# Will this change to a Trainium2 kernel pass its check?

The kernel runs 3 model parts in a row (aimv2, helium, llama1b) on the 8 cores of one Trainium2 chip. It is written with Tile and Bass and kept as a source tree under src/, which a build step joins into one file. The check builds it, runs it in the instruction-level simulator with the race detector on, and compares the outputs with a reference. The source before the change passes.

## The change

~~~diff
--- a/src/aimv2/close.py
+++ b/src/aimv2/close.py
@@ -1,6 +1,6 @@
 from concourse import mybir
 from src.aimv2 import config, output
-from src.common import consts, pe
+from src.common import consts, evac, pe
 ALU = mybir.AluOpType
 ACT = mybir.ActivationFunctionType
 def reduce(nc, A, L, R, h, p):
@@ -30,10 +30,11 @@
                                     start=True, stop=True)
         n[c] = bank, L.pe.up(last)
     for c, (bank, at) in n.items():
-        L.pe.hold(nc.vector, at)
-        at = L.dve.up(nc.vector.tensor_copy(out=A[f"a_rows{h}"][:, 0, c * 512:(c + 1) * 512], in_=A.f32(bank)[0:32, :]))
-        R.free(bank, L.dve)
-    L.dve.hold(nc.vector, at)
+        L.pe.hold(nc.vector if c else nc.scalar, at)
+        evac.copy(nc, L, "dve" if c else "act", A[f"a_rows{h}"][:, 0, c * 512:(c + 1) * 512], A.f32(bank)[0:32, :])
+        R.free(bank, L.dve if c else L.act)
+    L.act.hold(nc.vector, L.act.n)
+    L.dve.hold(nc.vector, L.dve.n)
     L.dve.up(nc.vector.tensor_copy(out=A[f"a_rows{h}"][:, 1, :], in_=A[f"a_rows{h}"][:, 0, :]))
-    L.dve.last(A[f"a_rows{h}"])
+    L.ends(A, act=f"a_rows{h}", dve=f"a_rows{h}")
 
--- a/src/aimv2/stages.py
+++ b/src/aimv2/stages.py
@@ -5,7 +5,6 @@
 from src.common import norms, pe
 from src.helium import angles, fold
 from src.helium import loads as h_loads
-from src.llama1b import cache
 from src.llama1b import loads as l_loads
 def attention(K):
     with K.section("aimv2_attention") as (nc, A, L, W, R):
@@ -31,8 +30,7 @@
             s = projection.project(nc, A, L, R, g, n)
             if g == 0:
                 L.pe.hold(nc.sync, A.ready["a_mixS", 0][1])
-                for name in ("q", "k"):
-                    h_loads.raw(nc, A, W, K.ins, name)
+                h_loads.raw(nc, A, W, K.ins, "q")
         pe.warm(nc, A, L, 2)
         n = projection.factor(nc, A, L, R, A["a_sq"], A["a_rs"][:, :], s, 1024, config.EPS)
         for h in range(2):
@@ -55,8 +53,6 @@
         hidden.down(nc, A, L, R, h, p, 0)
         if h == 0:
             fold.chunks(nc, A, L, W, "k", range(4 * p, 4 * p + 4))
-        else:
-            cache.pairs(nc, A, L, W, "K", p)
         L.ends(A, pe=f"a_wd a_hid{h}")
     send(K, h, p)
 def first_up(K):
@@ -65,8 +61,8 @@
             hidden.up(nc, A, L, R, h, m)
             if m == 1:
                 L.pe.hold(nc.sync, L.pe.n)
-                h_loads.raw(nc, A, W, K.ins, "v")
-                h_loads.output(nc, A, W, K.ins)
+                for name in ("k", "v"):
+                    h_loads.raw(nc, A, W, K.ins, name)
         L.ends(A, pe="a_wg a_wu a_hmT0 a_hmT1", act="a_sil0 a_sil1", dve="a_sil1 a_hid1")
 def second_up(K):
     with K.section("aimv2_up1") as (nc, A, L, W, R):
@@ -74,13 +70,17 @@
             hidden.up(nc, A, L, R, 1, m)
             if m == 1:
                 L.pe.hold(nc.sync, L.pe.n)
-                l_loads.cache(nc, A, W, K.ins, "K")
+                h_loads.output(nc, A, W, K.ins)
             fold.chunks(nc, A, L, W, "v", range(4 * m - 4, 4 * m))
         nc.scalar.preload_act_table_set(norms.TABLES)
         for p in range(2):
             s = closing.reduce(nc, A, L, R, 0, p)
         pe.warm(nc, A, L, 2)
         closing.norm(nc, A, L, R, 0, s)
+        L.dve.hold(nc.sync, L.dve.n)
+        l_loads.side(nc, A, W, K.ins, "v")
+        l_loads.side(nc, A, W, K.ins, "k")
+        l_loads.weights(nc, A, W, K.ins)
         L.ends(A, pe="a_wg a_wu a_hmT1 a_rp00 a_rp01 a_sq0 ones consts", act="a_sil1 a_y0 a_sq0 a_rs0 eps",
                dve="a_y0 a_rs0 a_x1")
     K.X.move(K.A["a_uT0"][:, :, :, :], K.A["a_u0"][:, :, :], repeat="R p k t -> S p R k t")
@@ -89,8 +89,7 @@
         for p in range(2):
             s = closing.reduce(nc, A, L, R, 1, p)
         L.pe.hold(nc.sync, L.pe.n)
-        l_loads.side(nc, A, W, K.ins, "v")
-        l_loads.side(nc, A, W, K.ins, "k")
+        l_loads.cache(nc, A, W, K.ins, "K")
         closing.norm(nc, A, L, R, 1, s)
         L.ends(A, pe="a_rp10 a_rp11 a_sq1 ones consts", act="a_y1 a_sq1 a_rs1 eps", dve="a_y1 a_rs1 a_x1")
     K.X.move(K.A["a_uT1"][:, :, :, :], K.A["a_u1"][:, :, :], repeat="R p k t -> S p R k t")
--- a/src/common/layout.py
+++ b/src/common/layout.py
@@ -1,14 +1,12 @@
 REGIONS = (
-    (("a_x", "a_hs", "a_hT", "a_wq", "a_wk", "a_wv", "a_qT", "a_kT", "a_v", "a_p", "a_pT", "a_mixT"),
-     ("a_yp00", "a_yp01", "a_yp10", "a_yp11", "a_sil0", "a_sil1", "a_hid0", "a_hid1", "l_K2", "l_V", "l_w")),
-    (("a_wo",),
-     ("l_KT", "l_wo")),
+    (("a_x", "a_hs", "a_hT", "a_wq", "a_wk", "a_wv", "a_qT", "a_kT", "a_v", "a_mixT"),
+     ("a_sil0", "a_sil1", "a_hid0", "a_hid1", "l_K2", "l_V", "l_w")),
+    (("a_p",), ("a_yp00", "a_yp01"), ("a_rows0",)),
+    (("a_pT",), ("a_yp10", "a_yp11"), ("a_rows1",)),
+    (("a_wo",), ("l_KT", "l_wo")),
     (("h_wq", "h_wk", "h_wv"),
      ("h_qb", "h_t2", "h_qr", "h_p0", "h_p1", "h_p2", "l_wk", "l_pT", "l_dg", "l_vx", "l_M", "l_kn", "l_a", "l_b")),
-    (("l_K",),
-     ("h_pT0", "h_pT1", "h_pT2", "l_p", "a_rows0")),
-    (("a_wg", "a_wu", "a_wd"),
-     ("l_V2", "l_yp", "l_qk", "l_v", "a_rows1"),
-     ("l_y2",)),
+    (("l_K",), ("h_pT0", "h_pT1", "h_pT2", "l_p")),
+    (("a_wg", "a_wu", "a_wd"), ("l_V2", "l_yp", "l_qk", "l_v"), ("l_y2",)),
 )
 
--- a/src/helium/stages.py
+++ b/src/helium/stages.py
@@ -30,7 +30,7 @@
     with K.section("helium_scout") as (nc, A, L, W, R):
         projection.scout(nc, A, L, R)
         L.pe.hold(nc.sync, L.pe.n)
-        l_loads.weights(nc, A, W, K.ins)
+        l_loads.cache(nc, A, W, K.ins, "V")
     K.X.move(K.A["h_x3A"][:, :, :, :], K.A["h_x3"][:, :, :], repeat="R p n t -> S p R n t")
 def output(K, i):
     with K.section(f"helium_output{i}") as (nc, A, L, W, R):
--- a/src/llama1b/stages.py
+++ b/src/llama1b/stages.py
@@ -8,9 +8,13 @@
 def constants(K):
     with K.section("llama1b_constants") as (nc, A, L, W, R):
         cache.constants(nc, A, L)
-def keys(K, pairs):
+def pairs(K):
+    with K.section("llama1b_pairs") as (nc, A, L, W, R):
+        for c in range(2):
+            cache.pairs(nc, A, L, W, "K", c)
+def keys(K, which):
     with K.section("llama1b_keys") as (nc, A, L, W, R):
-        for a in pairs:
+        for a in which:
             cache.turn(nc, A, L, R, a, "dve" if a % 2 else "act", 0)
 def values(K):
     with K.section("llama1b_values") as (nc, A, L, W, R):
@@ -25,7 +29,6 @@
     with K.section("llama1b_gain") as (nc, A, L, W, R):
         projections.gain(nc, A, L)
         L.dve.hold(nc.sync, 1)
-        loads.cache(nc, A, W, K.ins, "V")
         loads.output(nc, A, W, K.ins)
 def project(K):
     with K.section("llama1b_project") as (nc, A, L, W, R):
--- a/src/schedule.py
+++ b/src/schedule.py
@@ -17,41 +17,44 @@
         aimv2.second_up(K)
         aimv2.down(K, 1, 0)
         aimv2.down(K, 1, 1)
+        aimv2.rows(K, 0)
         helium.project(K, 0)
         helium.turn(K, 0)
         aimv2.close(K)
         helium.weights(K, 0)
-        llama.keys(K, range(0, 4))
-        aimv2.rows(K, 0)
         helium.mix(K, 0)
         llama.merge(K)
-        llama.keys(K, range(4, 8))
+        llama.pairs(K)
         aimv2.rows(K, 1)
+        llama.keys(K, range(0, 4))
         helium.scout(K)
         helium.send(K, 0)
         helium.project(K, 1)
         llama.gain(K)
         helium.turn(K, 1)
+        llama.project(K)
         aimv2.result(K, 0)
         aimv2.result(K, 1)
-        llama.project(K)
+        llama.keys(K, range(4, 8))
         helium.weights(K, 1)
+        llama.weights(K)
         helium.weights(K, 2)
-        llama.weights(K)
         helium.mix(K, 1)
         llama.values(K)
         llama.mix(K)
         helium.mix(K, 2)
+        store(K, outs[0][:, :].rearrange("(i p) n -> p i n", p=128), K.A["a_y0A"][:, :, :])
         llama.output(K)
         for i in range(3):
             helium.output(K, i)
+            if i:
+                store_block(K, outs, i - 1)
         llama.total(K)
-        results(K, outs)
-def results(K, outs):
-    nc, A = K.nc, K.A
+        store_block(K, outs, 2)
+        store(K, outs[2][:, :], K.A["l_y2"][:, :])
+def store(K, out, src):
     with K.tc.If(K.pid == 0):
-        nc.sync.dma_start(out=outs[0][:, :].rearrange("(i p) n -> p i n", p=128), in_=A["a_y0A"][:, :, :])
-        for i in range(3):
-            nc.sync.dma_start(out=outs[1][i * 128:(i + 1) * 128, :], in_=A[f"h_y1A{i}"][:, :, :].rearrange("p r n -> p (r n)"))
-        nc.sync.dma_start(out=outs[2][:, :], in_=A["l_y2"][:, :])
+        K.nc.sync.dma_start(out=out, in_=src)
+def store_block(K, outs, i):
+    store(K, outs[1][i * 128:(i + 1) * 128, :], K.A[f"h_y1A{i}"][:, :, :].rearrange("p r n -> p (r n)"))
 
~~~

## Review

The diff rewrites REGIONS in src/common/layout.py, moves a_p, a_pT, a_yp and a_rows tiles into new regions, and shifts the loads of l_K and l_V. This search starts from the name REGIONS: which code turns these tuples into addresses and guards?

~~~text
$ grep -rnE 'REGIONS|class |def |^from .*layout' src/common
src/common/kit.py:6:class Kit:
src/common/kit.py:7:    def __init__(self, tc, ins, tables):
src/common/kit.py:16:    def exchanges(self):
src/common/kit.py:21:    def warm(self, count):
src/common/kit.py:25:    def section(self, name):
src/common/arena.py:1:from src.common import layout
src/common/arena.py:4:def width(shape, dtype):
src/common/arena.py:9:class Arena:
src/common/arena.py:10:    def __init__(self, nc):
src/common/arena.py:13:    def place(self, name, shape, dtype=BF):
src/common/arena.py:18:    def plan(self, *tables):
src/common/arena.py:20:        for generations in layout.REGIONS:
src/common/arena.py:30:    def __getitem__(self, name):
src/common/arena.py:32:    def f32(self, b):
src/common/arena.py:34:    def bf16(self, b):
src/common/stream.py:1:class Stream:
src/common/stream.py:2:    def __init__(self, nc, A, lanes):
src/common/stream.py:5:    def open(self):
src/common/stream.py:8:    def load(self, name, src, part=None, key=None, queue=None):
src/common/stream.py:18:    def hold(self, engine, *keys):
src/common/lanes.py:2:class Lane:
src/common/lanes.py:3:    def __init__(self, home, name):
src/common/lanes.py:5:    def up(self, ins, by=1):
src/common/lanes.py:9:    def hold(self, engine, n):
src/common/lanes.py:13:    def last(self, *tensors):
src/common/lanes.py:15:class Lanes:
src/common/lanes.py:16:    def __init__(self, tc, loads):
src/common/lanes.py:20:    def ends(self, A, **names):
src/common/lanes.py:24:    def section(self, name):
src/common/evac.py:3:def copy(nc, L, on, out, in_, scale=1.0):
src/common/consts.py:12:def table():
src/common/consts.py:15:    def at(name):
src/common/consts.py:29:def get(arena, name, rows=128):
src/common/layout.py:1:REGIONS = (
src/common/ring.py:1:class Ring:
src/common/ring.py:2:    def __init__(self, A, banks):
src/common/ring.py:4:    def open(self):
src/common/ring.py:6:    def take(self, engine):
src/common/ring.py:13:    def free(self, bank, lane):
src/common/exchange.py:6:class Exchange:
(55 lines in all)
~~~

The search showed that REGIONS is read at line 20 of src/common/arena.py, inside Arena.plan. This read asks how plan places the generations of a region, whether overlapping tiles get any dependency, and what place does with names outside REGIONS.

~~~text
$ cat -n src/common/arena.py | sed -n '1,40p'
1	from src.common import layout
2	from src.common.dtypes import BF, F32
3	BASE = 16512
4	def width(shape, dtype):
5	    n = 2 if dtype == BF else 4
6	    for s in shape[1:]:
7	        n *= s
8	    return (n + 31) // 32 * 32
9	class Arena:
10	    def __init__(self, nc):
11	        self.nc, self.end, self.t, self.ready = nc, BASE, {}, {}
12	        self.banks = [nc.alloc_psum_tensor(f"bank{i}", (128, 512), F32) for i in range(8)]
13	    def place(self, name, shape, dtype=BF):
14	        t = self.nc.alloc_sbuf_tensor_at(name, tuple(shape), dtype, offset=self.end)
15	        self.end += width(shape, dtype)
16	        self.t[name] = t
17	        return t
18	    def plan(self, *tables):
19	        todo = {name: (shape, dtype) for table in tables for name, shape, dtype in table}
20	        for generations in layout.REGIONS:
21	            start = top = self.end
22	            for names in generations:
23	                self.end = start
24	                for name in names:
25	                    self.place(name, *todo.pop(name))
26	                top = max(top, self.end)
27	            self.end = top
28	        for name, (shape, dtype) in todo.items():
29	            self.place(name, shape, dtype)
30	    def __getitem__(self, name):
31	        return self.t[name]
32	    def f32(self, b):
33	        return self.banks[b][:, :]
34	    def bf16(self, b):
35	        return self.banks[b][:, :].bitcast(BF)
~~~

Arena.plan starts every generation of a region at the same offset and adds no guard there, so generations alias. From L.ends in the diff, listed at line 20 of src/common/lanes.py: how do sections, lanes and ends order accesses between sections?

~~~text
$ grep -rnE . src/common/lanes.py
1:from contextlib import contextmanager
2:class Lane:
3:    def __init__(self, home, name):
4:        self.home, self.sem, self.n, self.seen = home, home.tc.alloc_semaphore(name), 0, {}
5:    def up(self, ins, by=1):
6:        ins.then_inc(self.sem, by)
7:        self.n += by
8:        return self.n
9:    def hold(self, engine, n):
10:        if n > self.seen.get(engine.engine, 0):
11:            engine.wait_ge(self.sem, n)
12:            self.seen[engine.engine] = n
13:    def last(self, *tensors):
14:        self.home.done.setdefault((self.sem, self.n), []).extend(t[:] for t in tensors)
15:class Lanes:
16:    def __init__(self, tc, loads):
17:        self.tc, self.done = tc, None
18:        self.pe, self.act, self.dve, self.pool = (Lane(self, n) for n in ("pe", "act", "dve", "pool"))
19:        self.loads = [Lane(self, f"load{i}") for i in range(loads)]
20:    def ends(self, A, **names):
21:        for lane, text in names.items():
22:            getattr(self, lane).last(*(A[name] for name in text.split()))
23:    @contextmanager
24:    def section(self, name):
25:        lanes = [self.pe, self.act, self.dve, self.pool, *self.loads]
26:        for lane in lanes:
27:            lane.n, lane.seen = 0, {}
28:        self.done = {}
29:        with self.tc.tile_critical(name=name, done=self.done):
30:            yield
31:            for lane in lanes:
32:                if lane.n:
33:                    self.done.setdefault((lane.sem, lane.n), [])
34:        self.done = None
~~~

Arena.plan gives aliasing. The diff passes W to h_loads.raw and l_loads.cache, and src/common/stream.py holds the class Stream with load and hold: on which queue and semaphore does each load run, and what waits for it?

~~~text
$ grep -rnE . src/common/stream.py
1:class Stream:
2:    def __init__(self, nc, A, lanes):
3:        self.nc, self.A, self.lanes = nc, A, lanes
4:        self.at, self.ticket, self.past = 0, {}, set()
5:    def open(self):
6:        self.past |= set(self.ticket)
7:        self.ticket = {}
8:    def load(self, name, src, part=None, key=None, queue=None):
9:        engine = queue or self.nc.sync
10:        lane = self.lanes.loads[self.at % len(self.lanes.loads)]
11:        self.at += 1
12:        if lane.n:
13:            lane.hold(engine, lane.n)
14:        dst = self.A[name][:] if part is None else part
15:        lane.up(engine.dma_start(out=dst, in_=src), 16)
16:        self.ticket[key or name] = (lane, lane.n)
17:        lane.last(self.A[name])
18:    def hold(self, engine, *keys):
19:        for key in keys:
20:            assert key in self.ticket or key in self.past, key
21:            if key in self.ticket:
22:                lane, n = self.ticket[key]
23:                lane.hold(engine, n)
~~~

Lane counts restart per section, and the done map hands tensors to Tile. Stream.load waits on the lane it reuses when that lane already counts a load in the section. Hazards named: l_K aliases h_pT0 to h_pT2 while pairs now follows helium.weights(K, 0); a_rows0 aliases a_p; l_wk aliases h_wv. Which lines read or write l_K and h_pT?

~~~text
$ grep -rnE 'h_pT|l_K\b|"l_\{|f"l_|l_p\b|"h_pT|l_wk|l_K2|def pairs|\.pairs\(' src
src/aimv2/stages.py:59:            cache.pairs(nc, A, L, W, "K", p)
src/common/layout.py:3:     ("a_yp00", "a_yp01", "a_yp10", "a_yp11", "a_sil0", "a_sil1", "a_hid0", "a_hid1", "l_K2", "l_V", "l_w")),
src/common/layout.py:7:     ("h_qb", "h_t2", "h_qr", "h_p0", "h_p1", "h_p2", "l_wk", "l_pT", "l_dg", "l_vx", "l_M", "l_kn", "l_a", "l_b")),
src/common/layout.py:8:    (("l_K",),
src/common/layout.py:9:     ("h_pT0", "h_pT1", "h_pT2", "l_p", "a_rows0")),
src/llama1b/stages.py:18:            cache.pairs(nc, A, L, W, "V", c)
src/llama1b/mix.py:6:    n = L.pe.up(pe.turn(nc, [out[:, j * 64:(j + 1) * 64] for j in range(4)], [A["l_p"][:, j * 128:(j + 1) * 128] for j in range(4)],
src/llama1b/mix.py:29:    L.pe.last(A["l_p"], A["l_V2"], A["l_pT"], A["l_vx"], A["l_dg"], A["consts"])
src/llama1b/config.py:6:    ("l_w", (128, 16, 384), BF), ("l_wk", (128, 16, 64), BF), ("l_wv", (128, 16, 64), BF), ("l_wo", (128, 2, 2048), BF),
src/llama1b/config.py:8:    ("l_K", (128, 16, 4, 64), BF), ("l_V", (128, 16, 4, 64), BF), ("l_K2", (128, 8, 4, 2, 64), BF), ("l_V2", (128, 8, 4, 2, 64), BF),
src/llama1b/config.py:12:    ("l_vx", (64, 2, 64), BF), ("l_stat", (64, 8), F32), ("l_p", (64, 512), BF), ("l_pT", (128, 4, 64), BF),
src/llama1b/cache.py:16:def pairs(nc, A, L, W, which, c):
src/llama1b/cache.py:19:    n = L.dve.up(nc.vector.tensor_copy(out=A[f"l_{which}2"][:, 4 * c:4 * c + 4, :, :, :].rearrange("p a j two e -> p a two j e"), in_=src))
src/llama1b/cache.py:20:    L.dve.last(A["l_" + which], A[f"l_{which}2"])
src/llama1b/cache.py:27:                        [A["l_K2"][:, a, j, :, :].rearrange("p two e -> p (two e)") for j in range(4)], consts.get(A, "ident")))
src/llama1b/cache.py:33:    L.pe.last(A["l_K2"], A["consts"])
src/llama1b/scores.py:16:    st, p, s, sn = A["l_stat"], A["l_p"], A.f32(old)[0:64, :], A.f32(new)[0:64, 0:1]
src/llama1b/scores.py:34:    L.act.last(A["l_p"], A["l_stat"])
src/llama1b/scores.py:35:    L.dve.last(A["l_p"], A["l_stat"], A["l_dg"], A["consts"])
src/helium/stages.py:22:        L.ends(A, pe=f"h_p{i} h_v h_pT{i} consts", act=f"h_pT{i}", dve=f"h_pT{i}")
src/helium/config.py:15:    TENSORS += [(f"h_stat{_i}", (128, 3, 2), F32), (f"h_p{_i}", (128, 2, _n), BF), (f"h_pT{_i}", (128, _i + 1, 2, 128), BF),
src/helium/attend.py:36:    m, out = 2 * (i + 1), A[f"h_pT{i}"][:, :, :, :].rearrange("p j h t -> p (j h t)")
src/helium/attend.py:51:    n = L.pe.up(pe.group(nc, out, ((A["h_v"][:, j, :], A[f"h_pT{i}"][:, j, :, :]) for j in range(i + 1))))
~~~

Stream.load issues on nc.sync unless a queue is given and marks the loaded tile in done. The diff's schedule places helium.weights(K, 0) before llama.pairs(K), and src/helium/stages.py is in the diff: what do helium turn, weights and mix run and mark at their ends?

~~~text
$ cat -n src/helium/stages.py | sed -n '1,50p'
1	from src.helium import attend as attention
2	from src.helium import output as projection
3	from src.helium import qkv, rope
4	from src.llama1b import loads as l_loads
5	def project(K, p):
6	    with K.section(f"helium_qkv{p}") as (nc, A, L, W, R):
7	        for first in (0, 2):
8	            qkv.pair(nc, A, L, R, p, first, "dve" if first else "act")
9	        L.ends(A, pe=f"a_uT{p} h_fq h_fk h_fv", act="h_qb", dve="h_qb")
10	def turn(K, p):
11	    with K.section(f"helium_rope{p}") as (nc, A, L, W, R):
12	        rope.turn(nc, A, L, R, p, (0, 0))
13	        qkv.values(nc, A, L, R, p, 0)
14	        L.ends(A, pe="h_qb consts", act="h_v", dve="h_qb h_t2 h_qr h_csT")
15	def weights(K, i):
16	    with K.section(f"helium_weights{i}") as (nc, A, L, W, R):
17	        attention.weights(nc, A, L, R, i, attention.scores(nc, A, L, R, i, 0))
18	        L.ends(A, pe="h_qr consts", act=f"h_p{i} h_stat{i}", dve=f"h_p{i} h_stat{i}")
19	def mix(K, i):
20	    with K.section(f"helium_mix{i}") as (nc, A, L, W, R):
21	        attention.mix(nc, A, L, R, i, attention.turn(nc, A, L, R, i, 0), i == 0)
22	        L.ends(A, pe=f"h_p{i} h_v h_pT{i} consts", act=f"h_pT{i}", dve=f"h_pT{i}")
23	    if i == 0:
24	        K.X.move(K.A["h_scoutA"][:, :, :, :], K.A["h_scout"][:, :, :], repeat="R p h t -> S p R h t")
25	    else:
26	        send(K, i)
27	def send(K, i):
28	    K.X.move(K.A[f"h_mixA{i}"][:, :, :, :], K.A[f"h_mix{i}"][:, :, :], repeat="R p h t -> S p R h t")
29	def scout(K):
30	    with K.section("helium_scout") as (nc, A, L, W, R):
31	        projection.scout(nc, A, L, R)
32	        L.pe.hold(nc.sync, L.pe.n)
33	        l_loads.weights(nc, A, W, K.ins)
34	    K.X.move(K.A["h_x3A"][:, :, :, :], K.A["h_x3"][:, :, :], repeat="R p n t -> S p R n t")
35	def output(K, i):
36	    with K.section(f"helium_output{i}") as (nc, A, L, W, R):
37	        projection.block(nc, A, L, R, i)
38	    y1 = K.A[f"h_y1A{i}"]
39	    K.X.to_first(y1[:, :, :], lambda r: [(y1[:, r, :], K.A[f"h_y1{i}"][:, :])])
~~~

helium mix calls attention.turn and ends h_pT0 on PE, ACT and DVE, and lines 8 and 9 of layout.py put l_K and h_pT0 at one offset. From line 36 of src/helium/attend.py: which engine writes h_pT0 in mix(K, 0), what does it cover, and does it wait for a reader of l_K?

~~~text
$ cat -n src/helium/attend.py | sed -n '8,62p'
8	    n, tok, out = (i + 1) * 128, slice(i * 128, (i + 1) * 128), []
9	    for h in range(2):
10	        bank = R.take(nc.tensor)
11	        s = A.f32(bank)
12	        nc.tensor.matmul(s[:, 0:n], A["h_qr"][:, 1 + h, tok], A["h_qr"][:, 0, 0:n], start=True, stop=False)
13	        last = nc.tensor.matmul(s[:, tok], consts.get(A, "ident"), consts.get(A, "mask"), start=False, stop=True)
14	        out.append((bank, L.pe.up(last)))
15	    return out
16	def weights(nc, A, L, R, i, banks):
17	    n, st, e = (i + 1) * 128, A[f"h_stat{i}"], []
18	    for h, (bank, at) in enumerate(banks):
19	        s = A.f32(bank)[:, 0:n]
20	        L.pe.hold(nc.vector, at)
21	        m = L.dve.up(nc.vector.tensor_reduce(out=st[:, 0, h:h + 1], in_=s, axis=X, op=ALU.max, negate=True))
22	        L.dve.last(A.banks[bank])
23	        L.dve.hold(nc.scalar, m)
24	        e.append(L.act.up(nc.scalar.activation(out=A[f"h_p{i}"][:, h, :], in_=s, func=ACT.Exp, bias=st[:, 0, h:h + 1],
25	                                               accum_out=st[:, 1, h:h + 1])))
26	        R.free(bank, L.act)
27	    L.act.hold(nc.vector, e[1])
28	    r = L.dve.up(nc.vector.reciprocal(out=st[:, 2, :], in_=st[:, 1, :]))
29	    L.dve.hold(nc.vector, r)
30	    for h in range(2):
31	        p = A[f"h_p{i}"][:, h, :]
32	        n = L.dve.up(nc.vector.tensor_scalar(out=p, in0=p, scalar1=st[:, 2, h:h + 1], scalar2=None, op0=ALU.mult))
33	    return n
34	def turn(nc, A, L, R, i, at):
35	    L.dve.hold(nc.tensor, at)
36	    m, out = 2 * (i + 1), A[f"h_pT{i}"][:, :, :, :].rearrange("p j h t -> p (j h t)")
37	    for a in range(0, m, 4):
38	        blocks, bank = range(a, min(a + 4, m)), R.take(nc.tensor)
39	        n = L.pe.up(pe.turn(nc, [A.f32(bank)[:, (c - a) * 128:(c - a + 1) * 128] for c in blocks],
40	                            [A[f"h_p{i}"][:, c % 2, (c // 2) * 128:(c // 2) * 128 + 128] for c in blocks], consts.get(A, "ident")))
41	        on = "dve" if a else "act"
42	        L.pe.hold(nc.vector if a else nc.scalar, n)
43	        evac.copy(nc, L, on, out[:, a * 128:blocks[-1] * 128 + 128], A.f32(bank)[:, 0:len(blocks) * 128])
44	        R.free(bank, L.dve if a else L.act)
45	    return L.act.n, L.dve.n
46	def mix(nc, A, L, R, i, at, scout):
47	    L.act.hold(nc.tensor, at[0])
48	    L.dve.hold(nc.tensor, at[1])
49	    bank = R.take(nc.tensor)
50	    out = A.f32(bank)[:, 0:256].rearrange("p (h t) -> p h t", h=2)
51	    n = L.pe.up(pe.group(nc, out, ((A["h_v"][:, j, :], A[f"h_pT{i}"][:, j, :, :]) for j in range(i + 1))))
52	    L.pe.hold(nc.vector, n)
53	    if scout:
54	        L.dve.up(nc.vector.tensor_copy(out=A["h_scout"][:, :, :], in_=out[:, :, 1:32:2]))
55	        L.dve.last(A["h_scout"])
56	    L.dve.up(nc.vector.tensor_copy(out=A[f"h_mix{i}"][:, :, :], in_=out))
57	    R.free(bank, L.dve)
58	    L.dve.last(A[f"h_mix{i}"])
~~~

The pairs code sits at line 16 of src/llama1b/cache.py and marks l_K and l_K2 on DVE at line 20. The diff calls it after helium.mix(K, 0): which slice of l_K does pairs c read, and what wait does it take for the load?

~~~text
$ cat -n src/llama1b/cache.py | sed -n '1,36p'
1	from src.common import consts, evac, pe
2	def constants(nc, A, L):
3	    L.pool.up(nc.gpsimd.memset(A["l_Q"][:, :], 0.0))
4	    L.pool.up(nc.gpsimd.memset(A["l_ones"][:, :], 1.0))
5	    L.pool.last(A["l_Q"], A["l_ones"])
6	def angles(nc, A, L, W):
7	    W.hold(nc.gpsimd, ("l_cs", 0), ("l_cs", 1))
8	    for c in range(2):
9	        L.pool.up(nc.gpsimd.tensor_copy(out=A["l_cos"][:, c, :], in_=A["l_cs"][:, 0, :]))
10	        L.pool.up(nc.gpsimd.tensor_scalar_mul(A["l_sin"][:, c, :], A["l_cs"][:, 1, :], 1.0 if c else -1.0))
11	    L.pool.last(A["l_cs"], A["l_cos"], A["l_sin"])
12	def merge(nc, A, L, which):
13	    at = 256 if which == "k" else 320
14	    evac.copy(nc, L, "act", A["l_w"][:, :, at:at + 64], A["l_w" + which][:, :, :])
15	    L.act.last(A["l_w"], A["l_w" + which])
16	def pairs(nc, A, L, W, which, c):
17	    W.hold(nc.vector, ("l_" + which, c))
18	    src = A["l_" + which][:, 8 * c:8 * c + 8, :, :].rearrange("p (a two) j e -> p a two j e", two=2)
19	    n = L.dve.up(nc.vector.tensor_copy(out=A[f"l_{which}2"][:, 4 * c:4 * c + 4, :, :, :].rearrange("p a j two e -> p a two j e"), in_=src))
20	    L.dve.last(A["l_" + which], A[f"l_{which}2"])
21	    return n
22	def turn(nc, A, L, R, a, on, at):
23	    L.dve.hold(nc.tensor, at)
24	    bank = R.take(nc.tensor)
25	    out = A.f32(bank)
26	    n = L.pe.up(pe.turn(nc, [out[:, j * 128:(j + 1) * 128] for j in range(4)],
27	                        [A["l_K2"][:, a, j, :, :].rearrange("p two e -> p (two e)") for j in range(4)], consts.get(A, "ident")))
28	    lane = L.dve if on == "dve" else L.act
29	    L.pe.hold(nc.vector if on == "dve" else nc.scalar, n)
30	    evac.copy(nc, L, on, A["l_KT"][:, a, :], out)
31	    R.free(bank, lane)
32	    lane.last(A["l_KT"])
33	    L.pe.last(A["l_K2"], A["consts"])
~~~

The l_K bytes are the open hazard, and its answer depends on how Tile treats two tensors at one address in tile_critical, which src/common/lanes.py calls with done. Which files in docs/ and lines define tile_critical and track overlap, release or stale owners of SBUF bytes?

~~~text
$ grep -rnE 'tile_critical|stale|overlap|uninit|overwritten|another tensor' docs
(library or docs, not printed)
~~~

Since h_pT0 is written by scalar copy and cache.pairs later reads l_K on vector, the kind of failure matters: where in lib/ is a read of overwritten or unwritten SBUF reported?

~~~text
$ grep -rnE '(stale|uninit|[Oo]verlap|clobber|overwrit|another tensor|unwritten|not been written|never written|owner).*(read|[Ee]rror|SBUF|sbuf|tensor)|def tile_critical' lib/concourse
(library or docs, not printed)
~~~

The library search is to settle how the failure is reported. The l_K load moves, by the last hunk of src/aimv2/stages.py, into the section that reduces half 1: does its wait or section end put the load before helium.mix(K, 0), and does anything else reload l_K?

~~~text
$ cat -n src/aimv2/stages.py | sed -n '46,104p'
46	        fold.chunks(nc, A, L, W, "q", range(8))
47	        L.ends(A, dve="h_g2 h_g")
48	        angles.turn(nc, A, L, R)
49	        pe.warm(nc, A, L, 16)
50	def send(K, h, p):
51	    K.X.move(K.A[f"a_rp{h}{p}"][:, :, :, :], K.A[f"a_yp{h}{p}"][:, :, :, :].rearrange("p s k t -> p (s k t)"),
52	             rearrange="R p (S k t) -> S p R k t", sizes=dict(R=8, S=8, k=4, t=32))
53	def down(K, h, p):
54	    with K.section(f"aimv2_down{h}{p}") as (nc, A, L, W, R):
55	        hidden.down(nc, A, L, R, h, p, 0)
56	        if h == 0:
57	            fold.chunks(nc, A, L, W, "k", range(4 * p, 4 * p + 4))
58	        else:
59	            cache.pairs(nc, A, L, W, "K", p)
60	        L.ends(A, pe=f"a_wd a_hid{h}")
61	    send(K, h, p)
62	def first_up(K):
63	    with K.section("aimv2_up0") as (nc, A, L, W, R):
64	        for h, m in ((0, 0), (0, 1), (0, 2), (1, 0)):
65	            hidden.up(nc, A, L, R, h, m)
66	            if m == 1:
67	                L.pe.hold(nc.sync, L.pe.n)
68	                h_loads.raw(nc, A, W, K.ins, "v")
69	                h_loads.output(nc, A, W, K.ins)
70	        L.ends(A, pe="a_wg a_wu a_hmT0 a_hmT1", act="a_sil0 a_sil1", dve="a_sil1 a_hid1")
71	def second_up(K):
72	    with K.section("aimv2_up1") as (nc, A, L, W, R):
73	        for m in (1, 2):
74	            hidden.up(nc, A, L, R, 1, m)
75	            if m == 1:
76	                L.pe.hold(nc.sync, L.pe.n)
77	                l_loads.cache(nc, A, W, K.ins, "K")
78	            fold.chunks(nc, A, L, W, "v", range(4 * m - 4, 4 * m))
79	        nc.scalar.preload_act_table_set(norms.TABLES)
80	        for p in range(2):
81	            s = closing.reduce(nc, A, L, R, 0, p)
82	        pe.warm(nc, A, L, 2)
83	        closing.norm(nc, A, L, R, 0, s)
84	        L.ends(A, pe="a_wg a_wu a_hmT1 a_rp00 a_rp01 a_sq0 ones consts", act="a_sil1 a_y0 a_sq0 a_rs0 eps",
85	               dve="a_y0 a_rs0 a_x1")
86	    K.X.move(K.A["a_uT0"][:, :, :, :], K.A["a_u0"][:, :, :], repeat="R p k t -> S p R k t")
87	def close(K):
88	    with K.section("aimv2_close") as (nc, A, L, W, R):
89	        for p in range(2):
90	            s = closing.reduce(nc, A, L, R, 1, p)
91	        L.pe.hold(nc.sync, L.pe.n)
92	        l_loads.side(nc, A, W, K.ins, "v")
93	        l_loads.side(nc, A, W, K.ins, "k")
94	        closing.norm(nc, A, L, R, 1, s)
95	        L.ends(A, pe="a_rp10 a_rp11 a_sq1 ones consts", act="a_y1 a_sq1 a_rs1 eps", dve="a_y1 a_rs1 a_x1")
96	    K.X.move(K.A["a_uT1"][:, :, :, :], K.A["a_u1"][:, :, :], repeat="R p k t -> S p R k t")
97	def rows(K, h):
98	    with K.section(f"aimv2_rows{h}") as (nc, A, L, W, R):
99	        closing.rows(nc, A, L, R, h)
100	        L.ends(A, pe=f"a_y{h} consts")
101	    if h == 0:
102	        K.X.move(K.A["h_x20"][:, 0, :], K.A["a_rows0"][16:32, :, :].rearrange("t c n -> t (c n)"), rearrange="R t (S n) -> S (R t) n",
103	                 sizes=dict(S=8))
104	    else:
~~~

lib/concourse/bass_interp_rust.pyi:461-463 says that by default a read of unwritten bytes, or of bytes last written through another tensor, raises, and that this is turned off for runs that do not test data values. Close issues the new l_K load. Open: side and weights loads now follow fold.chunks of h_wv: which lines define these loads, fold.chunks, and evac.copy's lane?

~~~text
$ grep -rnE 'W\.load\(|def (cache|side|weights|raw|chunks|copy)\(|f"h_(w|f)|A\["h_(w|f)[a-z]*"\]|lane\.up|on == |W\.hold\(' src
src/aimv2/norm.py:6:    W.hold(nc.vector, ("a_g2", 0), ("a_g2", 1))
src/aimv2/norm.py:11:    W.hold(nc.scalar, ("a_x", i))
src/aimv2/norm.py:18:    W.hold(nc.tensor, "ident")
src/aimv2/output.py:7:    W.hold(nc.tensor, *(("a_xr", i) for i in range(4)))
src/aimv2/loads.py:7:    W.load("consts", table[:, ident], part=A["consts"][:, ident], key="ident", queue=nc.scalar)
src/aimv2/loads.py:9:        W.load("a_x", x[i * 128:(i + 1) * 128, :], part=A["a_x"][:, i, :], key=("a_x", i))
src/aimv2/loads.py:11:        W.load("a_g2", ins[g][:].rearrange("(p k) -> p k", k=8), part=A["a_g2"][:, c, :], key=("a_g2", c), queue=nc.scalar)
src/aimv2/loads.py:13:        W.load("a_w" + name, interleaved(ins["aimv2_w_" + name]))
src/aimv2/loads.py:17:        W.load("a_wo", ins["aimv2_w_o"][:, cols].rearrange("(h p) n -> p h n", p=128), part=A["a_wo"][:, :, cols], key=("a_wo", c))
src/aimv2/loads.py:21:        W.load("a_xr", x[bass.ds(pid * 16 + 128 * i, 16), :], part=A["a_xr"][i * 16:(i + 1) * 16, :], key=("a_xr", i))
src/aimv2/loads.py:25:            W.load(to, interleaved(ins["aimv2_w_" + name])[:, c::2, :], part=A[to][:, c::2, :], key=(to, c))
src/aimv2/loads.py:27:    W.load("consts", table[:, rest], part=A["consts"][:, rest], key="consts")
src/aimv2/loads.py:31:        W.load("a_wd", down[0:256, cols].rearrange("(m p) n -> p m n", p=128), part=A["a_wd"][:, 0:2, cols], key=("a_wd", c, 0))
src/aimv2/loads.py:32:        W.load("a_wd", down[256:352, cols], part=A["a_wd"][0:96, 2, cols], key=("a_wd", c, 1))
src/aimv2/attend.py:21:    engine, lane = (nc.vector, L.dve) if on == "dve" else (nc.scalar, L.act)
src/aimv2/qkv.py:11:        W.hold(nc.tensor, "a_w" + name)
src/aimv2/qkv.py:17:    engine, lane = (nc.vector, L.dve) if on == "dve" else (nc.scalar, L.act)
src/common/stream.py:15:        lane.up(engine.dma_start(out=dst, in_=src), 16)
src/common/evac.py:3:def copy(nc, L, on, out, in_, scale=1.0):
src/common/evac.py:4:    if on == "act":
src/llama1b/stages.py:36:def weights(K):
src/llama1b/cache.py:7:    W.hold(nc.gpsimd, ("l_cs", 0), ("l_cs", 1))
src/llama1b/cache.py:17:    W.hold(nc.vector, ("l_" + which, c))
src/llama1b/cache.py:28:    lane = L.dve if on == "dve" else L.act
src/llama1b/cache.py:29:    L.pe.hold(nc.vector if on == "dve" else nc.scalar, n)
src/llama1b/scores.py:15:def weights(nc, A, L, R, new, old, at):
src/llama1b/loads.py:2:    W.load("l_g", ins["llama1b_g_a"][:].rearrange("(r q n) -> q r n", r=8, n=2), part=A["l_g"][:, :].rearrange("q (r n) -> q r n", n=2))
src/llama1b/loads.py:4:        W.load("l_cs", ins[name][0:1, :].to_broadcast((16, 32)), part=A["l_cs"][:, c, :], key=("l_cs", c))
src/llama1b/loads.py:5:def cache(nc, A, W, ins, which):
src/llama1b/loads.py:9:        W.load("l_" + which, src[:, part, :, :], part=A["l_" + which][:, part, :, :], key=("l_" + which, c))
src/llama1b/loads.py:10:def weights(nc, A, W, ins):
src/llama1b/loads.py:12:        W.load("l_w", ins["llama1b_w_q"][:, :].rearrange("(r q n) m -> q n r m", r=8, n=2)[:, n, :, :], part=A["l_w"][:, n::2, 0:256], key=("l_w", n))
src/llama1b/loads.py:13:def side(nc, A, W, ins, which):
src/llama1b/loads.py:14:    W.load("l_w" + which, ins["llama1b_w_" + which][:, :].rearrange("(r q n) m -> q r (n m)", r=8, n=2),
src/llama1b/loads.py:20:        W.load("l_wo", w[:, :, cols], part=A["l_wo"][:, :, cols], key=("l_wo", c))
src/helium/stages.py:15:def weights(K, i):
src/helium/angles.py:3:    W.hold(nc.gpsimd, ("h_cs", 0), ("h_cs", 1))
src/helium/output.py:8:        pairs = [(A["h_wo"][:, j, n::2], A["h_scoutA"][:, j // 2, j % 2, :]) for j in range(16)]
src/helium/output.py:15:    L.pe.last(A["h_wo"], A["h_scoutA"], A["h_x20"], A["consts"])
src/helium/output.py:19:    n = L.pe.up(pe.group(nc, out, ((A[f"h_mixA{i}"][:, j // 2, j % 2, :], A["h_wo"][:, j, :]) for j in range(16))))
(52 lines in all)
~~~

Closed by src/llama1b/loads.py:9-14: cache loads l_K, side loads l_wk or l_wv, weights loads l_w. Those lines did not show fold.chunks, its engine or the body of evac.copy, so l_wk over h_wk and h_wv in second_up stays open. The l_K hazard is closed as firing. The verdict asks: does the check report the read of l_K after h_pT0 as a bad read?

## Verdict

1. The change moves the l_K load from second_up to close (src/aimv2/stages.py) and cache.pairs on "K" from aimv2.down(K, 1, p) to llama.pairs, after helium.mix(K, 0).
2. arena.py:20-27 starts each generation of a region at one offset, with no guard. Layout keeps l_K and h_pT0 as first tiles of two generations, so they share their first byte.
3. Before, pairs ended in aimv2.down(K, 1, 1), ahead of helium.mix(K, 0), so l_K was dead when h_pT0 was written.
4. Now close loads l_K, and helium.mix(K, 0) runs attention.turn, where attend.py:36-43 writes all of h_pT0. Its shape is (128, 1, 2, 128) in BF: 1 * 2 * 128 * 2 = 512 bytes per partition. An l_K block [:, 0, :, :] is 4 * 64 * 2 = 512 bytes.
5. llama.pairs with c = 0 reads l_K[:, 0:8] (cache.py:18-19). The hold at line 17 emits a wait only for a load of its own section (stream.py:5-7 and 18-23), and no line read reloads l_K in between. Block 0 then holds h_pT0. An order between these accesses restores no bytes.
6. bass_interp_rust.pyi:462 says reads of another tensor's bytes raise by default, so a bad read is likely reported before any output comparison.
7. Open: l_wk shares a region with h_wk and h_wv; its load waits for DVE, but fold's engine was not read. The new a_p, a_pT, a_yp and a_rows regions were also not traced to their last readers. These weigh less than step 5.

Forecast: bad read.

## The check

~~~text
tile_stack_aimv2_helium_llama1b.py: 43 modules, 1382 lines
E   concourse.bass_interp.WorkerFailure: Worker process crashed during simulation: 1 (exit code 1), 2 (exit code 1), 4 (exit code 1), 5 (exit code 1), 6 (exit code 1), 7 (exit code 1), 8 (exit code 1)
E   Worker 1 raised RuntimeError: Attempt to read data for sbuf tensor timed_kernel/l_K_139 (id: 51) accessed memory that's potentially conflicting with
E     - timed_kernel/h_pT0_140 (debug: Some(OpDebugInfo(OpDebugInfoData { op_name: None, tensorizer_id: None, filename: Some("tile_stack_aimv2_helium_llama1b.py"), lineno: Some(684), bass_funcname: Some("common_arena__Arena.place"), kernel_name: Some("test_tile_stack_aimv2_helium_llama1b:timed_kernel"), 
E    [len(self.mem_ids) = 141]
E   caused by RuntimeError: in instruction I-1462: OpDebugInfo(OpDebugInfoData { op_name: None, tensorizer_id: None, filename: Some("tile_stack_aimv2_helium_llama1b.py"), lineno: Some(1058), bass_funcname: Some("llama1b_cache__pairs"), kernel_name: Some("test_tile_stack_aimv2_helium_llama1b:timed_kernel"), 
E   (The other workers' errors are in this exception's `raised`, and on stderr.)
1 failed
~~~

## Finding the cause

The check answered yes: the read of l_K in cache.pairs met bytes last written through h_pT0. The cure could move h_pT0 to dead bytes, for example those of a_wg, a_wu and a_wd. Which shapes do the config lines give for the tiles of layout.py?

~~~text
$ grep -rnE '\(f?"[ahl]_(\{|w|V2|yp|qk|v|y2|pT|p\{|pT\{)|h_pT' src
src/aimv2/config.py:8:    ("a_wq", (128, 8, 128), BF), ("a_wk", (128, 8, 128), BF), ("a_wv", (128, 8, 128), BF),
src/aimv2/config.py:9:    ("a_wo", (128, 8, 1024), BF), ("a_wg", (128, 8, 352), BF), ("a_wu", (128, 8, 352), BF), ("a_wd", (128, 3, 1024), BF),
src/aimv2/config.py:11:    ("a_qT", (128, 512), BF), ("a_kT", (128, 512), BF), ("a_v", (128, 4, 128), BF),
src/aimv2/config.py:12:    ("a_stat", (128, 4, 3), F32), ("a_p", (128, 4, 512), BF), ("a_pT", (128, 4, 512), BF),
src/aimv2/config.py:25:        TENSORS += [(f"a_yp{_h}{_p}", (128, 8, 4, 32), BF), (f"a_rp{_h}{_p}", (128, 8, 4, 32), BF)]
src/aimv2/mlp.py:9:    for name in ("a_wg", "a_wu"):
src/aimv2/loads.py:13:        W.load("a_w" + name, interleaved(ins["aimv2_w_" + name]))
src/aimv2/loads.py:17:        W.load("a_wo", ins["aimv2_w_o"][:, cols].rearrange("(h p) n -> p h n", p=128), part=A["a_wo"][:, :, cols], key=("a_wo", c))
src/aimv2/loads.py:31:        W.load("a_wd", down[0:256, cols].rearrange("(m p) n -> p m n", p=128), part=A["a_wd"][:, 0:2, cols], key=("a_wd", c, 0))
src/aimv2/loads.py:32:        W.load("a_wd", down[256:352, cols], part=A["a_wd"][0:96, 2, cols], key=("a_wd", c, 1))
src/common/layout.py:4:    (("a_p",), ("a_yp00", "a_yp01"), ("a_rows0",)),
src/common/layout.py:5:    (("a_pT",), ("a_yp10", "a_yp11"), ("a_rows1",)),
src/common/layout.py:6:    (("a_wo",), ("l_KT", "l_wo")),
src/common/layout.py:7:    (("h_wq", "h_wk", "h_wv"),
src/common/layout.py:9:    (("l_K",), ("h_pT0", "h_pT1", "h_pT2", "l_p")),
src/common/layout.py:10:    (("a_wg", "a_wu", "a_wd"), ("l_V2", "l_yp", "l_qk", "l_v"), ("l_y2",)),
src/llama1b/config.py:6:    ("l_w", (128, 16, 384), BF), ("l_wk", (128, 16, 64), BF), ("l_wv", (128, 16, 64), BF), ("l_wo", (128, 2, 2048), BF),
src/llama1b/config.py:8:    ("l_K", (128, 16, 4, 64), BF), ("l_V", (128, 16, 4, 64), BF), ("l_K2", (128, 8, 4, 2, 64), BF), ("l_V2", (128, 8, 4, 2, 64), BF),
src/llama1b/config.py:11:    ("l_qk", (16, 5, 64), BF), ("l_v", (16, 64), BF), ("l_Q", (128, 8 * PITCH), BF), ("l_kn", (128, 8), BF),
src/llama1b/config.py:12:    ("l_vx", (64, 2, 64), BF), ("l_stat", (64, 8), F32), ("l_p", (64, 512), BF), ("l_pT", (128, 4, 64), BF),
src/llama1b/config.py:13:    ("l_dg", (64, 64), BF), ("l_M", (128, 2, 16), BF), ("l_yp", (16, 2048), BF), ("l_rp", (128, 2048), BF), ("l_y2", (16, 2048), BF),
src/llama1b/loads.py:12:        W.load("l_w", ins["llama1b_w_q"][:, :].rearrange("(r q n) m -> q n r m", r=8, n=2)[:, n, :, :], part=A["l_w"][:, n::2, 0:256], key=("l_w", n))
src/llama1b/loads.py:14:    W.load("l_w" + which, ins["llama1b_w_" + which][:, :].rearrange("(r q n) m -> q r (n m)", r=8, n=2),
src/llama1b/loads.py:20:        W.load("l_wo", w[:, :, cols], part=A["l_wo"][:, :, cols], key=("l_wo", c))
src/helium/stages.py:22:        L.ends(A, pe=f"h_p{i} h_v h_pT{i} consts", act=f"h_pT{i}", dve=f"h_pT{i}")
src/helium/config.py:5:    ("h_wq", (128, 2, 8, 256), BF), ("h_wk", (128, 2, 8, 128), BF), ("h_wv", (128, 2, 8, 128), BF), ("h_wo", (128, 16, 256), BF),
src/helium/config.py:10:    ("h_v", (128, 3, 128), BF), ("h_x20", (128, 1, 256), BF), ("h_x21", (128, 2, 256), BF),
src/helium/config.py:15:    TENSORS += [(f"h_stat{_i}", (128, 3, 2), F32), (f"h_p{_i}", (128, 2, _n), BF), (f"h_pT{_i}", (128, _i + 1, 2, 128), BF),
src/helium/fold.py:4:PAIRS = {"q": ("h_wq", "h_fq"), "k": ("h_wk", "h_fk"), "v": ("h_wv", "h_fv")}
src/helium/loads.py:11:            W.load("h_w" + name, split(w[c * 1024:(c + 1) * 1024, :].rearrange("(p k) m -> p k m", k=8)),
src/helium/loads.py:12:                   part=split(A["h_w" + name][:, c, :, :]), key=("h_w" + name, c, b))
src/helium/loads.py:16:        W.load("h_wo", w[:, 8 * c:8 * c + 8, :], part=A["h_wo"][:, 8 * c:8 * c + 8, :], key=("h_wo", c))
src/helium/attend.py:36:    m, out = 2 * (i + 1), A[f"h_pT{i}"][:, :, :, :].rearrange("p j h t -> p (j h t)")
src/helium/attend.py:51:    n = L.pe.up(pe.group(nc, out, ((A["h_v"][:, j, :], A[f"h_pT{i}"][:, j, :, :]) for j in range(i + 1))))
~~~

Besides h_pT0 there may be a second fault in the check's output. The message named worker 1 alone in its text, and the crash list holds seven workers. This asks: does check.log show any other tile conflict or race?

~~~text
$ cat -n check.log | sed -n '1,60p'
1	INFO:   [tile-sched] seeded slot tags at schedule_block entry: 0
2	INFO: coresim phase load the stock activation tables: 1.57s wall, 0.77s cpu in this process
3	INFO: coresim shared blob: 0.03GiB/core x 8 cores = 0.20GiB (poisoned at alloc) less 0.04GiB of inputs used in place; top mems: aimv2_w_o=0.00GiB, out_1=0.00GiB, timed_kernel/a_y0A_185=0.00GiB, out_0=0.00GiB, llama1b_w_q=0.00GiB, llama1b_w_o=0.00GiB, llama1b_v_past=0.00GiB, llama1b_k_past=0.00GiB; the run needs 0.2GiB (extra 0.0GiB), 0.2GiB fits
4	INFO: coresim phase allocate and poison shared mems (71 mems): 0.13s wall, 0.70s cpu in this process
5	INFO: forking 8 workers one after another
6	Worker: 1, cores: [0]
7	Worker: 2, cores: [1]
8	Worker: 3, cores: [2]
9	Worker: 4, cores: [3]
10	Worker: 5, cores: [4]
11	Worker: 6, cores: [5]
12	Worker: 7, cores: [6]
13	Worker: 8, cores: [7]
14	INFO: coresim phase fork 8 workers: 0.44s wall, 0.43s cpu in this process
15	INFO: coresim phase copy 0.1 GB of inputs into 8 cores (0.0 GB used in place): 0.03s wall, 0.07s cpu in this process
16	Worker 6 failed:
17	RuntimeError: in instruction I-1462: OpDebugInfo(OpDebugInfoData { op_name: None, tensorizer_id: None, filename: Some("tile_stack_aimv2_helium_llama1b.py"), lineno: Some(1058), bass_funcname: Some("llama1b_cache__pairs"), kernel_name: Some("test_tile_stack_aimv2_helium_llama1b:timed_kernel"), ant_traceback: Some("  File \"test_sim_stack_aimv2_helium_llama1b.py\", line 1161, in test_tile_stack_aimv2_helium_llama1b\n    _rtest()\n  File \"test_sim_stack_aimv2_helium_llama1b.py\", line 867, in test_tile_stack_aimv2_helium_llama1b\n    _ret = tile_stack_aimv2_helium_llama1b_kernel(tc, ins, outs)\n  File \"src/main.py:14, in tile_stack_aimv2_helium_llama1b_kernel\n    schedule__run(tc, ins, outs)\n  File \"src/schedule.py:27, in schedule__run\n    llama1b_stages__pairs(K)\n  File \"src/
33	RuntimeError: Attempt to read data for sbuf tensor timed_kernel/l_K_139 (id: 51) accessed memory that's potentially conflicting with
36	Worker 4 failed:
[cut]
~~~

Where pairs may run depends on the order of sections. The diff shows src/schedule.py only in part, so this read asks: which sections stand between aimv2.close, which issues the l_K load, and llama.pairs, and which use a_wg, a_wu and a_wd after aimv2.down(K, 1, 1)?

~~~text
$ cat -n src/schedule.py | sed -n '1,62p'
1	from src.aimv2 import config as a_config
2	from src.aimv2 import stages as aimv2
3	from src.common import consts, kit
4	from src.helium import config as h_config
5	from src.helium import stages as helium
6	from src.llama1b import config as l_config
7	from src.llama1b import stages as llama
8	def run(tc, ins, outs):
9	    K = kit.Kit(tc, ins, (consts.TENSORS, a_config.TENSORS, h_config.TENSORS, l_config.TENSORS))
10	    with K.exchanges():
11	        aimv2.attention(K)
12	        llama.constants(K)
13	        aimv2.output(K)
14	        aimv2.first_up(K)
15	        aimv2.down(K, 0, 0)
16	        aimv2.down(K, 0, 1)
17	        aimv2.second_up(K)
18	        aimv2.down(K, 1, 0)
19	        aimv2.down(K, 1, 1)
20	        aimv2.rows(K, 0)
21	        helium.project(K, 0)
22	        helium.turn(K, 0)
23	        aimv2.close(K)
24	        helium.weights(K, 0)
25	        helium.mix(K, 0)
26	        llama.merge(K)
27	        llama.pairs(K)
28	        aimv2.rows(K, 1)
29	        llama.keys(K, range(0, 4))
30	        helium.scout(K)
31	        helium.send(K, 0)
32	        helium.project(K, 1)
33	        llama.gain(K)
34	        helium.turn(K, 1)
35	        llama.project(K)
36	        aimv2.result(K, 0)
37	        aimv2.result(K, 1)
38	        llama.keys(K, range(4, 8))
39	        helium.weights(K, 1)
40	        llama.weights(K)
41	        helium.weights(K, 2)
42	        helium.mix(K, 1)
43	        llama.values(K)
44	        llama.mix(K)
45	        helium.mix(K, 2)
46	        store(K, outs[0][:, :].rearrange("(i p) n -> p i n", p=128), K.A["a_y0A"][:, :, :])
47	        llama.output(K)
48	        for i in range(3):
49	            helium.output(K, i)
50	            if i:
51	                store_block(K, outs, i - 1)
52	        llama.total(K)
53	        store_block(K, outs, 2)
54	        store(K, outs[2][:, :], K.A["l_y2"][:, :])
55	def store(K, out, src):
56	    with K.tc.If(K.pid == 0):
57	        K.nc.sync.dma_start(out=out, in_=src)
58	def store_block(K, outs, i):
59	    store(K, outs[1][i * 128:(i + 1) * 128, :], K.A[f"h_y1A{i}"][:, :, :].rearrange("p r n -> p (r n)"))
~~~

Config gives a_wg and a_wu 8 * 352 * 2 = 5632 bytes each and a_wd 3 * 1024 * 2 = 6144, and schedule.py:19 ends aimv2.down before mix at line 25. The printed lines of check.log name no other read than that of l_K, which the check's message sets against h_pT0. Left open earlier: on which engine does fold.chunks read h_wv?

~~~text
$ cat -n src/helium/fold.py | sed -n '1,30p'
1	from concourse import mybir
2	from src.helium import config
3	ALU = mybir.AluOpType
4	PAIRS = {"q": ("h_wq", "h_fq"), "k": ("h_wk", "h_fk"), "v": ("h_wv", "h_fv")}
5	def gains(nc, A, L, W):
6	    W.hold(nc.vector, "h_g2")
7	    for c, scale in enumerate((config.SCALE, 1.0)):
8	        n = L.dve.up(nc.vector.tensor_scalar(out=A["h_g"][:, c, :, :], in0=A["h_g2"][:, :, :], scalar1=scale, scalar2=None, op0=ALU.mult))
9	    L.dve.hold(nc.vector, n)
10	def chunks(nc, A, L, W, name, ks):
11	    raw, out = PAIRS[name]
12	    w, g, first = A[raw], A["h_g"][:, 0 if name == "q" else 1, :, :], {}
13	    W.hold(nc.vector, *((raw, c, b) for c in range(2) for b in range(2)))
14	    for k in ks:
15	        first[k] = L.dve.up(nc.vector.tensor_scalar(out=A[out][:, k, :], in0=w[:, 0, k, :], scalar1=g[:, 0, k:k + 1], scalar2=None,
16	                                                    op0=ALU.mult))
17	    for k in ks:
18	        L.dve.hold(nc.vector, first[k])
19	        f = A[out][:, k, :]
20	        L.dve.up(nc.vector.scalar_tensor_tensor(out=f, in0=w[:, 1, k, :], scalar=g[:, 1, k:k + 1], in1=f, op0=ALU.mult, op1=ALU.add))
21	    L.dve.last(A[raw], A[out], A["h_g"])
~~~

The schedule shows no aimv2.down after line 19, yet names in a grep list decide who still touches a_wg, a_wu and a_wd bytes. This asks: which lines of src/ name these three tiles, l_V2, l_yp, l_qk or l_v?

~~~text
$ grep -rnE 'a_w[gud]|l_V2|l_yp|l_qk|"l_v"|l_y2' src
src/aimv2/stages.py:56:        L.ends(A, pe=f"a_wd a_hid{h}")
src/aimv2/stages.py:66:        L.ends(A, pe="a_wg a_wu a_hmT0 a_hmT1", act="a_sil0 a_sil1", dve="a_sil1 a_hid1")
src/aimv2/stages.py:84:        L.ends(A, pe="a_wg a_wu a_hmT1 a_rp00 a_rp01 a_sq0 ones consts", act="a_sil1 a_y0 a_sq0 a_rs0 eps",
src/aimv2/config.py:9:    ("a_wo", (128, 8, 1024), BF), ("a_wg", (128, 8, 352), BF), ("a_wu", (128, 8, 352), BF), ("a_wd", (128, 3, 1024), BF),
src/aimv2/mlp.py:9:    for name in ("a_wg", "a_wu"):
src/aimv2/mlp.py:30:                            ((A["a_wd"][0:w, m, k::8], A[f"a_hid{h}"][0:w, m, :]) for m, (_, w) in enumerate(config.F_CHUNKS)))
src/aimv2/loads.py:23:    for name, to in (("gate", "a_wg"), ("up", "a_wu")):
src/aimv2/loads.py:31:        W.load("a_wd", down[0:256, cols].rearrange("(m p) n -> p m n", p=128), part=A["a_wd"][:, 0:2, cols], key=("a_wd", c, 0))
src/aimv2/loads.py:32:        W.load("a_wd", down[256:352, cols], part=A["a_wd"][0:96, 2, cols], key=("a_wd", c, 1))
src/schedule.py:54:        store(K, outs[2][:, :], K.A["l_y2"][:, :])
src/common/layout.py:10:    (("a_wg", "a_wu", "a_wd"), ("l_V2", "l_yp", "l_qk", "l_v"), ("l_y2",)),
src/llama1b/stages.py:49:    K.X.to_first(K.A["l_rp"][:, :], lambda r: [(K.A["l_rp"][16 * r:16 * r + 16, :], K.A["l_yp"][:, :])])
src/llama1b/mix.py:20:        pairs = [(A["l_V2"][:, a, j, :, :].rearrange("p two e -> p (two e)"), A["l_pT"][:, j, cols]) for j in range(4)]
src/llama1b/mix.py:29:    L.pe.last(A["l_p"], A["l_V2"], A["l_pT"], A["l_vx"], A["l_dg"], A["consts"])
src/llama1b/config.py:8:    ("l_K", (128, 16, 4, 64), BF), ("l_V", (128, 16, 4, 64), BF), ("l_K2", (128, 8, 4, 2, 64), BF), ("l_V2", (128, 8, 4, 2, 64), BF),
src/llama1b/config.py:11:    ("l_qk", (16, 5, 64), BF), ("l_v", (16, 64), BF), ("l_Q", (128, 8 * PITCH), BF), ("l_kn", (128, 8), BF),
src/llama1b/config.py:13:    ("l_dg", (64, 64), BF), ("l_M", (128, 2, 16), BF), ("l_yp", (16, 2048), BF), ("l_rp", (128, 2048), BF), ("l_y2", (16, 2048), BF),
src/llama1b/output.py:9:        evac.copy(nc, L, on, A["l_yp"][:, cols], out)
src/llama1b/output.py:12:    L.act.last(A["l_yp"])
src/llama1b/output.py:13:    L.dve.last(A["l_yp"])
src/llama1b/output.py:33:        evac.copy(nc, L, on, A["l_y2"][:, cols], out)
src/llama1b/output.py:36:    L.act.last(A["l_y2"])
src/llama1b/output.py:37:    L.dve.last(A["l_y2"])
src/llama1b/rope.py:16:    v = L.dve.up(nc.vector.tensor_scalar(out=A["l_v"][:, :], in0=psum[:, 320:384], scalar1=A["l_rs"][:, :], scalar2=None, op0=ALU.mult))
src/llama1b/rope.py:19:    n = L.dve.up(nc.vector.tensor_tensor(out=A["l_qk"][:, :, :], in0=a[:, :, :, :].rearrange("p h c e -> p h (c e)"),
src/llama1b/rope.py:28:        last = nc.tensor.matmul(ps[:, g * 16:(g + 1) * 16], A["l_qk"][:, g, :], one, start=True, stop=True)
src/llama1b/rope.py:32:    v = L.pe.up(nc.tensor.matmul(vx, consts.get(A, "rep", 16), A["l_v"][:, :], start=True, stop=True))
src/llama1b/rope.py:45:    L.pe.last(A["l_qk"], A["l_v"], A["consts"])
src/llama1b/rope.py:47:    L.dve.last(*(A[x] for x in ("l_a", "l_b", "l_rs", "l_cos", "l_sin", "l_qk", "l_v", "l_Q", "l_kn")))
~~~

fold.py:15-20 reads h_wv on nc.vector, counted on L.dve, which the new hold in second_up covers, so that hazard closes. The grep's only readers of a_wd are in mlp.py, so its bytes are likely dead before mix. This run asks: does moving h_pT0 there let the check pass?

The message names a read of l_K in cache.pairs whose bytes were last written through h_pT0. layout.py:9 puts both at one offset. aimv2.close now issues the l_K load, schedule.py:25 then runs helium.mix(K, 0), where attend.py:43 writes h_pT0, and schedule.py:27 runs llama.pairs after that. The diff lines that set it off take cache.pairs out of aimv2.down and put llama.pairs after the mix. The patch moves h_pT0 behind l_v, over bytes of a_wd. That older generation takes 5632 + 5632 + 6144 = 17408 bytes; the newer one takes l_V2 8192, l_yp 4096, l_qk 640, l_v 128 and h_pT0 512, together 13568, so the region does not grow. aimv2.down(K, 1, 1) at schedule.py:19 precedes the mix.

~~~diff
--- a/src/common/layout.py
+++ b/src/common/layout.py
@@ -6,7 +6,7 @@
     (("a_wo",), ("l_KT", "l_wo")),
     (("h_wq", "h_wk", "h_wv"),
      ("h_qb", "h_t2", "h_qr", "h_p0", "h_p1", "h_p2", "l_wk", "l_pT", "l_dg", "l_vx", "l_M", "l_kn", "l_a", "l_b")),
-    (("l_K",), ("h_pT0", "h_pT1", "h_pT2", "l_p")),
-    (("a_wg", "a_wu", "a_wd"), ("l_V2", "l_yp", "l_qk", "l_v"), ("l_y2",)),
+    (("l_K",), ("h_pT1", "h_pT2", "l_p")),
+    (("a_wg", "a_wu", "a_wd"), ("l_V2", "l_yp", "l_qk", "l_v", "h_pT0"), ("l_y2",)),
 )
 
~~~

The check likely passes: l_K keeps its bytes until llama.pairs has read them, and h_pT1, h_pT2 and l_p are written later than that in the schedule. A fault further on that the crash at l_K hid remains possible.

~~~text
tile_stack_aimv2_helium_llama1b.py: 43 modules, 1382 lines
Relative error of output 0 in the simulator: 3.955e-03
Relative error of output 1 in the simulator: 6.542e-03
Relative error of output 2 in the simulator: 7.873e-03
1 passed
~~~

## Why

In src/common/layout.py, l_K and h_pT0 open two generations of one region, and Arena.plan in src/common/arena.py starts both at the same offset. The change issues the l_K load in aimv2.close and moves cache.pairs for "K" from aimv2.down(K, 1, p) to llama.pairs, after helium.mix(K, 0). In that mix attention.turn writes h_pT0, and the check's message names a read of l_K in cache.pairs that conflicts with h_pT0. With only h_pT0 moved behind l_v, over bytes of a_wd, the check passed.

In these runs, l_K and h_pT0 on shared bytes failed when h_pT0 was written between the load and the read of l_K; the source before the change, with that read ahead of the write, and the version with h_pT0 elsewhere passed.

Read before the verdict: src/common/arena.py:1-40, src/helium/stages.py:1-50, src/helium/attend.py:8-62, src/llama1b/cache.py:1-36, src/aimv2/stages.py:46-104.
